# Will this change to a Trainium2 kernel pass its check?

The kernel runs 3 model parts in a row (tinystar, lstm, stablelm) on the 8 cores of one Trainium2 chip. It is written with Tile and Bass and kept as a source tree under src/, which a build step joins into one file. The check builds it, runs it in the instruction-level simulator with the race detector on, and compares the outputs with a reference. The source before the change passes.

## The change

~~~diff
--- a/src/duet.py
+++ b/src/duet.py
@@ -14,7 +14,7 @@
     def drive(self, i, quarters, step=(0, 1)):
         return lambda s: cell.drive(s, self.arena, self.c, self.ls, i, quarters, step)
     def second_drive(self, s):
-        s.pe.wait(s.dve, 2)
+        s.pe.wait(s.dve, s.dve.n)
         self.drive(0, range(4), (1,))(s)
     def by_step(self, n):
         return lambda s: s.give(("inputs", n // 2), s.dve, cell.by_step(s, s.dve, self.ls, n // 2, n % 2))
@@ -41,33 +41,31 @@
         low, high = (0, 1), (2, 3)
         return (
             (self.pump(2), self.second_drive, self.own_inputs(0), self.by_step(2), self.by_step(3), self.drive(1, low), self.turn(1)),
-            (self.pump(2), self.own_inputs(1), self.drive(1, high), self.turn(1)),
-            (self.pump(2), self.project(0), self.first_rows, self.by_step(4), self.by_step(5), self.drive(2, low), self.turn(1)),
-            (self.pump(2), self.own_inputs(2), self.drive(2, high), self.statistics, self.by_step(6), self.by_step(7), self.turn(1)),
-            (self.pump(2), self.own_inputs(3), self.turned, self.drive(3, low), self.turn(1)),
-            (self.pump(2), self.drive(3, high), self.qkv(0)),
-            (self.pump(2), self.qkv(1), self.project(1)),
-            (self.pump(2), self.qkv(2), self.project(2)),
+            (self.pump(2), self.own_inputs(1), self.drive(1, high), self.turn(3)),
+            (self.pump(2), self.project(0), self.first_rows, self.by_step(4), self.turn(3)),
+            (self.pump(2), self.by_step(5), self.own_inputs(2), self.drive(2, low), self.drive(2, high), self.statistics, self.turn(1)),
+            (self.pump(2), self.turned, self.by_step(6), self.turn(3)),
+            (self.pump(2), self.by_step(7), self.own_inputs(3), self.drive(3, low), self.drive(3, high), self.turn(1)),
+            (self.pump(2), self.qkv(0), self.project(1), self.turn(2)),
+            (self.pump(2), self.qkv(1), self.project(2), self.turn(2)),
         )
     def sends(self):
         ls, sl, gather = self.ls, self.sl, self.exchange.gather
         inputs = lambda n: lambda: start.send_inputs(ls, self.exchange, n)
-        tokens = lambda n: lambda: self.outputs.tokens(self.exchange, ls, n)
         rows = lambda i: lambda: self.outputs.rows(self.exchange, ls, i)
-        return ((inputs(4), inputs(5)), (inputs(6), inputs(7)), (lambda: gather(sl.x[:], ls.first[:]),), (tokens(0), tokens(1)),
-                (tokens(2), tokens(3), rows(0)), (tokens(4), tokens(5)), (tokens(6), tokens(7), rows(1)), (rows(2),))
+        return ((inputs(4),), (inputs(5),), (lambda: gather(sl.x[:], ls.first[:]), inputs(6)), (inputs(7),), (rows(0),), (), (rows(1),), (rows(2),))
     def run(self, x, outputs):
         self.outputs = outputs
         lanes, arena, c, ls, sl = self.lanes, self.arena, self.c, self.ls, self.sl
         start.turned(lanes, arena, c, ls, x, self.exchange)
         start.start_state(lanes, arena, c, ls)
-        with Section(lanes, "wait") as s:
-            self.keys.turn(s, 5)
         for n, (pieces, sends) in enumerate(zip(self.pieces(), self.sends())):
-            steps.run(lanes, arena, c, ls, n, self.exchange, pieces, sends)
+            steps.run(lanes, arena, c, ls, n, self.exchange, self.turn(3), pieces, sends)
             if n == 3:
                 norm.power(lanes, c, sl)
+        outputs.tokens(self.exchange, ls)
         with Section(lanes, "last_rows") as s:
+            self.qkv(2)(s)
             self.stream.pump(s, len(self.stream.loads) - self.stream.sent)
             self.keys.turn(s, 32 - self.keys.next)
             self.spread(s)
--- a/src/lstm/steps.py
+++ b/src/lstm/steps.py
@@ -1,14 +1,14 @@
 from src.common.order import Section
 from src.lstm import cell
-def run(lanes, arena, c, p, n, exchange, pieces, after):
+def run(lanes, arena, c, p, n, exchange, wait, pieces, after):
     i, t = divmod(n, 2)
     with Section(lanes, f"step{n}") as s:
         if n == 0:
             state = p.h0t
             first, ready = cell.back(s, arena, p, 0, 0, state)
-            for k in range(2):
-                cell.by_step(s, s.dve, p, 0, k)
-            s.pe.wait(s.dve, 1)
+            wait(s)
+            ready, _ = (cell.by_step(s, s.dve, p, 0, k) for k in range(2))
+            s.pe.wait(s.dve, ready)
             cell.drive(s, arena, c, p, 0, range(4), (0,))
             first = ready = s.pe.n
         else:
--- a/src/outputs.py
+++ b/src/outputs.py
@@ -1,7 +1,6 @@
 from src.common.types import BF16, P
 from src.lstm.config import SEQS, STEPS
 from src.tinystar.config import D
-PARTS = 8
 class Outputs:
     def __init__(self, nc, outs):
         self.nc, self.outs = nc, outs
@@ -9,9 +8,8 @@
         self.y1 = [nc.dram_tensor(f"y1all{i}", [SEQS, 8, 2 * P], BF16, addr_space="Shared") for i in range(STEPS // 2)]
     def buffers(self):
         return [self.y0[:, :, :], *(t[:, :, :] for t in self.y1)]
-    def tokens(self, exchange, ls, n):
-        cols = slice(n * D // PARTS, (n + 1) * D // PARTS)
-        exchange.gather(self.y0[:, :, cols], ls.y0[:, cols])
+    def tokens(self, exchange, ls):
+        exchange.gather(self.y0[:, :, :], ls.y0[:])
     def rows(self, exchange, ls, i):
         exchange.gather(self.y1[i][:, :, :], ls.y1[i][:].rearrange("b t u -> b (t u)"))
     def store(self, n):
--- a/src/schedule.py
+++ b/src/schedule.py
@@ -4,7 +4,7 @@
 from src.common.order import Lanes, Section
 from src.common.stream import Stream
 from src.duet import Duet
-from src.outputs import PARTS, Outputs
+from src.outputs import Outputs
 from src.lstm import load as lstm_load
 from src.lstm.config import STEPS
 from src.lstm.plan import Plan as LstmPlan
@@ -14,7 +14,7 @@
 from src.tinystar import layers as tinystar
 from src.tinystar import load as tinystar_load
 from src.tinystar.plan import Plan as TinystarPlan
-SENDS = 2 + STEPS + STEPS + 1 + PARTS + STEPS // 2 + 2 + 1
+SENDS = 2 + STEPS + STEPS + 1 + 1 + STEPS // 2 + 2 + 1
 def all_loads(ins, c, ts, ls, sl):
     first, second = tinystar_load.loads(ins, ts, 0), tinystar_load.loads(ins, ts, 1)
     halves = stablelm_load.cache(sl.keys, ins["stablelm_k_past"], 2)
@@ -22,6 +22,8 @@
     values = stablelm_load.cache(sl.values, ins["stablelm_v_past"], 2)
     w_q, w_k, w_v, w_o = stablelm_load.weights(ins, sl)
     slots = ts.slots.tensors
+    for load in values[12:14]:
+        load.over(sl.w[2])
     w_back, w_in, h0a, h0b, c0, *rest = lstm_load.loads(ins, c, ls)
     start = [c0.over(slots[6]), *rest, w_v.over(slots[6]), h0a.over(slots[0]), w_q.over(slots[0]), h0b.over(slots[1]), w_k.over(slots[1])]
     wkv, w_q1, w_o1 = second[:3]
--- a/src/stablelm/heads.py
+++ b/src/stablelm/heads.py
@@ -28,6 +28,7 @@
     for k in range(KT):
         nc.tensor.matmul(ps, lhsT=p.ht[:, k, :], rhs=p.w[n][:, k, :], start=k == 0, stop=False)
     k = s.pe.mark(nc.tensor.matmul(ps, lhsT=c.ones[:, 0:P], rhs=p.bias[:, cols], start=False, stop=True))
+    s.give(p.w[n].name, s.pe, k)
     lane, do = (s.dve, nc.vector.tensor_copy) if n % 2 else (s.act, nc.scalar.copy)
     lane.wait(s.pe, k)
     s.give(bank, lane, lane.mark(do(p.qkv[:, cols], ps)))
~~~

## Review

The diff calls over(sl.w[2]) on the existing loads values[12:14] in src/schedule.py and moves qkv(2), whose matmuls read w[2], to the last_rows section. Starting from that hunk: in what order do the loads stand, and what are the tensors around them placed over?

~~~text
$ cat -n src/schedule.py | sed -n '1,80p'
1	from src.common.arena import Arena
2	from src.common.consts import Consts
3	from src.common.exchange import Exchange
4	from src.common.order import Lanes, Section
5	from src.common.stream import Stream
6	from src.duet import Duet
7	from src.outputs import PARTS, Outputs
8	from src.lstm import load as lstm_load
9	from src.lstm.config import STEPS
10	from src.lstm.plan import Plan as LstmPlan
11	from src.stablelm import load as stablelm_load
12	from src.stablelm.keys import Keys
13	from src.stablelm.plan import Plan as StablelmPlan
14	from src.tinystar import layers as tinystar
15	from src.tinystar import load as tinystar_load
16	from src.tinystar.plan import Plan as TinystarPlan
17	SENDS = 2 + STEPS + STEPS + 1 + PARTS + STEPS // 2 + 2 + 1
18	def all_loads(ins, c, ts, ls, sl):
19	    first, second = tinystar_load.loads(ins, ts, 0), tinystar_load.loads(ins, ts, 1)
20	    halves = stablelm_load.cache(sl.keys, ins["stablelm_k_past"], 2)
21	    keys = [halves[i:i + 2] for i in range(0, len(halves), 2)]
22	    values = stablelm_load.cache(sl.values, ins["stablelm_v_past"], 2)
23	    w_q, w_k, w_v, w_o = stablelm_load.weights(ins, sl)
24	    slots = ts.slots.tensors
25	    w_back, w_in, h0a, h0b, c0, *rest = lstm_load.loads(ins, c, ls)
26	    start = [c0.over(slots[6]), *rest, w_v.over(slots[6]), h0a.over(slots[0]), w_q.over(slots[0]), h0b.over(slots[1]), w_k.over(slots[1])]
27	    wkv, w_q1, w_o1 = second[:3]
28	    return [*first, wkv, *keys[0], w_q1, w_o1, *second[3:9], w_back, w_in, *keys[1], *keys[2], *keys[3], *second[9:], *keys[4], *start,
29	            *(half for pair in keys[5:] for half in pair), *values, w_o]
30	def run(tc, ins, outs):
31	    nc = tc.nc
32	    arena, lanes = Arena(nc), Lanes(tc)
33	    ts, ls, sl = TinystarPlan(arena), LstmPlan(arena), StablelmPlan(arena)
34	    outputs = Outputs(nc, outs)
35	    c = Consts(lanes, arena)
36	    stream = Stream(lanes)
37	    stream.add(all_loads(ins, c, ts, ls, sl))
38	    keys = Keys(lanes, arena, c, sl)
39	    buffers = [*(t[:] for t in (*ts.kvall, *ls.xt, *ls.state, sl.x, *sl.mixall, sl.y2all)), *outputs.buffers()]
40	    vectors = lanes.dma("sl_vectors")
41	    with Exchange(tc, SENDS, buffers) as exchange:
42	        def between():
43	            with Section(lanes, "sl_small") as s:
44	                stablelm_load.small(s, ins, sl, vectors)
45	        def before_last():
46	            with Section(lanes, "sl_columns") as s:
47	                stablelm_load.columns(s, arena, c, sl, 4)
48	        tinystar.run(lanes, arena, c, ts, stream, exchange, ins, between, before_last, keys)
49	        Duet(lanes, arena, c, ls, sl, keys, stream, exchange).run(ts.x, outputs)
50	    nc.sync.dma_start(out=outs[2][:, :], in_=sl.y2all[:].rearrange("b r n -> b (r n)"))
~~~

The list opens with tinystar's loads, with pairs of key halves among the rest; then come start, the remaining key halves, values and w_o last. Some loads carry an .over call that names a further tensor. The call load.over and Stream(lanes) come from src/common/stream.py: what does over record, and how does pump wait?

~~~text
$ cat -n src/common/stream.py | sed -n '1,60p'
1	RING = 10
2	class Load:
3	    def __init__(self, tensor, *copies, run=None):
4	        self.tensor, self.copies, self.names, self.run = tensor, copies, [tensor.name], run
5	    def over(self, *tensors):
6	        self.names += [t.name for t in tensors]
7	        return self
8	class Slots:
9	    def __init__(self, tensors):
10	        self.tensors, self.put, self.got = tensors, 0, 0
11	    def free(self, s, *tensors):
12	        s.hand(s.pe, *tensors)
13	        for t in tensors:
14	            s.give(t.name, s.pe)
15	    def load(self, view):
16	        self.put += 1
17	        t = self.tensors[(self.put - 1) % len(self.tensors)]
18	        return Load(t, (t[:], view))
19	    def halves(self, low, high):
20	        load = self.load(low)
21	        half = load.tensor.shape[0] // 2
22	        return Load(load.tensor, (load.tensor[0:half], low), (load.tensor[half:], high))
23	    def take(self):
24	        self.got += 1
25	        return self.tensors[(self.got - 1) % len(self.tensors)]
26	class Stream:
27	    def __init__(self, lanes):
28	        self.lanes = lanes
29	        self.rings = [lanes.dma(f"ring{i}") for i in range(RING)]
30	        self.loads, self.sent = [], 0
31	    def add(self, loads):
32	        self.loads += loads
33	    def pump(self, s, n=1):
34	        for load in self.loads[self.sent:self.sent + n]:
35	            lane = self.rings[self.sent % RING]
36	            s.sp.wait(lane, lane.n)
37	            s.claim(s.sp, *load.names)
38	            for out, in_ in load.copies:
39	                s.load(lane, out, in_, run=load.run)
40	            s.hand(lane, load.tensor)
41	            s.arrivals.setdefault(load.tensor.name, []).append((lane, lane.n))
42	            self.sent += 1
~~~

The order of loads was shown; where values and w[2] lie was not. The import of StablelmPlan in src/schedule.py points to src/stablelm/plan.py: which bytes do values, w and the other tiles take, and which names share them?

~~~text
$ cat -n src/stablelm/plan.py | sed -n '1,60p'
1	from src.common.types import BF16, F32, P
2	from src.stablelm.config import BATCH, CHUNK, GROUPS, HALF, HEADS, KT, OWN, PER, ROT, RUN
3	KB = 1024
4	VALUES = (("ring", 18 * KB), ("ring", 27 * KB), ("ring", 36 * KB), ("ring", 45 * KB), ("raw", 0), ("ring", 0), ("ring", 54 * KB), ("raw", 8 * KB))
5	class Plan:
6	    def __init__(self, arena):
7	        const = arena.region("const", skip=14 * KB + 512)
8	        self.rows = const.take("sl_rows", [2 * KT, P], BF16)
9	        self.vec = const.take("sl_vec", [P, 2 * KT], F32)
10	        self.bias = const.take("sl_bias", [1, 3 * OWN], BF16)
11	        self.cs16 = const.take("sl_cs16", [P, 4, ROT], BF16)
12	        self.cs = const.take("sl_cs", [P, 4, ROT], F32)
13	        self.stack = const.take("sl_stack", [P, OWN // HEADS], BF16)
14	        self.place = const.take("sl_place", [P, PER], F32)
15	        self.quarter = const.take("sl_quarter", [P, GROUPS], F32)
16	        self.w = [arena.region("ring", skip=skip * KB).take(f"sl_w{n}", [P, KT, OWN], BF16) for n, skip in (("q", 0), ("k", 9), ("v", 54))]
17	        self.w_o = arena.region("ring", skip=9 * KB).take("sl_w_o", [P, KT, OWN], BF16)
18	        keys = arena.region("keys")
19	        self.keys = [keys.take(f"sl_k{i}", [P, CHUNK, RUN], BF16) for i in range(BATCH // CHUNK)]
20	        self.values = [arena.region(name, skip=skip).take(f"sl_v{i}", [P, CHUNK, RUN], BF16) for i, (name, skip) in enumerate(VALUES)]
21	        early = arena.region("act")
22	        self.x = early.take("sl_x", [P, 8, P], BF16)
23	        self.xown = early.take("sl_xown", [P, OWN], BF16)
24	        self.st = early.take("sl_st", [P, 2, 6], F32)
25	        self.mv = early.take("sl_mv", [P, 2], F32)
26	        self.rstd = early.take("sl_rstd", [P, 1], F32)
27	        self.stat = early.take("sl_stat", [P, 8, GROUPS], F32)
28	        early = arena.region("act", skip=3 * KB)
29	        self.qkv = early.take("sl_qkv", [P, 3 * OWN], F32)
30	        self.rot = early.take("sl_rot", [P, 2, 8 * 2 * ROT], F32)
31	        self.qd = early.take("sl_qd", [P, HEADS, P], BF16)
32	        self.qx = early.take("sl_qx", [P, 8, BATCH], BF16)
33	        self.xn = arena.region("act", skip=43904).take("sl_xn", [P, HALF], BF16)
34	        late = arena.region("act", skip=12 * KB)
35	        self.quarters = late.take("sl_quarters", [P, GROUPS, P], F32)
36	        self.turned = late.take("sl_turned", [P, GROUPS, P], F32)
37	        self.back = late.take("sl_back", [P, GROUPS, P], BF16)
38	        self.weights = late.take("sl_weights", [P, GROUPS, P], BF16)
39	        self.px = [late.take(f"sl_px{g}", [P, 2, 8, PER], BF16) for g in range(GROUPS)]
40	        self.y2all = late.take("sl_y2all", [P, 8, OWN], BF16)
41	        self.ht = arena.region("act", skip=26112).take("sl_ht", [P, KT, P], BF16)
42	        late = arena.region("act", skip=26112)
43	        self.m1 = late.take("sl_m1", [P, HEADS, P], BF16)
44	        self.mix32 = late.take("sl_mix32", [P, OWN], F32)
45	        self.mixb = late.take("sl_mixb", [P, OWN], BF16)
46	        self.mixt = [late.take(f"sl_mixt{i}", [P, 2, P // 2], BF16) for i in range(2)]
47	        self.y2 = late.take("sl_y2", [P, OWN], BF16)
48	        self.conv = late.take("sl_conv", [P, 2, P], F32)
49	        self.mixall = [late.take(f"sl_mixall{i}", [P, 8, 2, P // 2], BF16) for i in range(2)]
~~~

The order of loads was shown, not how the pieces use them. The diff hunks of src/duet.py rearrange turns and qkv and leave pump(2) at the head of each step's pieces: what do pump, turn, qkv, own_inputs and run do?

~~~text
$ cat -n src/duet.py | sed -n '1,80p'
1	from src.common import norm
2	from src.common.order import Section
3	from src.lstm import cell, project, start, steps
4	from src.stablelm import attend, heads, load, output
5	class Duet:
6	    def __init__(self, lanes, arena, c, ls, sl, keys, stream, exchange):
7	        self.lanes, self.arena, self.c, self.ls, self.sl, self.stream, self.exchange = lanes, arena, c, ls, sl, stream, exchange
8	        self.keys = keys
9	        self.own = [lanes.dma(f"own{i}") for i in range(5)]
10	    def turn(self, n):
11	        return lambda s: self.keys.turn(s, n)
12	    def pump(self, n):
13	        return lambda s: self.stream.pump(s, n)
14	    def drive(self, i, quarters, step=(0, 1)):
15	        return lambda s: cell.drive(s, self.arena, self.c, self.ls, i, quarters, step)
16	    def second_drive(self, s):
17	        s.pe.wait(s.dve, 2)
18	        self.drive(0, range(4), (1,))(s)
19	    def by_step(self, n):
20	        return lambda s: s.give(("inputs", n // 2), s.dve, cell.by_step(s, s.dve, self.ls, n // 2, n % 2))
21	    def own_inputs(self, i):
22	        def piece(s):
23	            s.sp.wait(s.dve, s.dve.n)
24	            project.own_columns(s, self.c, self.ls, i, self.own[i])
25	        return piece
26	    def project(self, i):
27	        return lambda s: project.pair(s, self.arena, self.c, self.ls, i, 7)
28	    def first_rows(self, s):
29	        project.first_rows(s, self.arena, self.c, self.ls, 6)
30	    def statistics(self, s):
31	        heads.statistics(s, self.sl)
32	        load.own_input(s, self.c, self.sl, self.own[4])
33	    def turned(self, s):
34	        heads.turned(s, self.arena, self.c, self.sl)
35	    def qkv(self, part):
36	        return lambda s: heads.project(s, self.arena, self.c, self.sl, part)
37	    def spread(self, s):
38	        n = heads.rotate(s, self.sl)
39	        heads.spread(s, self.arena, self.c, self.sl, n)
40	    def pieces(self):
41	        low, high = (0, 1), (2, 3)
42	        return (
43	            (self.pump(2), self.second_drive, self.own_inputs(0), self.by_step(2), self.by_step(3), self.drive(1, low), self.turn(1)),
44	            (self.pump(2), self.own_inputs(1), self.drive(1, high), self.turn(1)),
45	            (self.pump(2), self.project(0), self.first_rows, self.by_step(4), self.by_step(5), self.drive(2, low), self.turn(1)),
46	            (self.pump(2), self.own_inputs(2), self.drive(2, high), self.statistics, self.by_step(6), self.by_step(7), self.turn(1)),
47	            (self.pump(2), self.own_inputs(3), self.turned, self.drive(3, low), self.turn(1)),
48	            (self.pump(2), self.drive(3, high), self.qkv(0)),
49	            (self.pump(2), self.qkv(1), self.project(1)),
50	            (self.pump(2), self.qkv(2), self.project(2)),
51	        )
52	    def sends(self):
53	        ls, sl, gather = self.ls, self.sl, self.exchange.gather
54	        inputs = lambda n: lambda: start.send_inputs(ls, self.exchange, n)
55	        tokens = lambda n: lambda: self.outputs.tokens(self.exchange, ls, n)
56	        rows = lambda i: lambda: self.outputs.rows(self.exchange, ls, i)
57	        return ((inputs(4), inputs(5)), (inputs(6), inputs(7)), (lambda: gather(sl.x[:], ls.first[:]),), (tokens(0), tokens(1)),
58	                (tokens(2), tokens(3), rows(0)), (tokens(4), tokens(5)), (tokens(6), tokens(7), rows(1)), (rows(2),))
59	    def run(self, x, outputs):
60	        self.outputs = outputs
61	        lanes, arena, c, ls, sl = self.lanes, self.arena, self.c, self.ls, self.sl
62	        start.turned(lanes, arena, c, ls, x, self.exchange)
63	        start.start_state(lanes, arena, c, ls)
64	        with Section(lanes, "wait") as s:
65	            self.keys.turn(s, 5)
66	        for n, (pieces, sends) in enumerate(zip(self.pieces(), self.sends())):
67	            steps.run(lanes, arena, c, ls, n, self.exchange, pieces, sends)
68	            if n == 3:
69	                norm.power(lanes, c, sl)
70	        with Section(lanes, "last_rows") as s:
71	            self.stream.pump(s, len(self.stream.loads) - self.stream.sent)
72	            self.keys.turn(s, 32 - self.keys.next)
73	            self.spread(s)
74	            self.project(3)(s)
75	        outputs.rows(self.exchange, ls, 3)
76	        outputs.store(0)
77	        with Section(lanes, "decode") as s:
78	            d = attend.Decode(s, arena, c, sl)
79	            d.prepare()
80	            for g in range(4):
~~~

The records were shown: over appends names, pump claims them at issue, and w[2] is sl_wv at ring 54 KB, the base of sl_v6 too. Section and Lanes come from src/common/order.py: what do claim, hand, give and wait do?

~~~text
$ cat -n src/common/order.py | sed -n '1,80p'
1	class Lane:
2	    def __init__(self, engine, sem):
3	        self.engine, self.sem, self.n, self.seen = engine, sem, 0, {}
4	    def mark(self, inst, by=1):
5	        inst.then_inc(self.sem, by)
6	        self.n += by
7	        return self.n
8	    def wait(self, other, n):
9	        if n > self.seen.get(other, 0):
10	            self.engine.wait_ge(other.sem, n)
11	            self.seen[other] = n
12	    def wait_self(self):
13	        self.wait(self, self.n)
14	class Lanes:
15	    def __init__(self, tc):
16	        nc = tc.nc
17	        self.tc, self.nc = tc, nc
18	        self.pe = Lane(nc.tensor, tc.alloc_semaphore("lane_pe"))
19	        self.act = Lane(nc.scalar, tc.alloc_semaphore("lane_act"))
20	        self.dve = Lane(nc.vector, tc.alloc_semaphore("lane_dve"))
21	        self.pool = Lane(nc.gpsimd, tc.alloc_semaphore("lane_pool"))
22	        self.sp = Lane(nc.sync, None)
23	        self.dmas = []
24	    def dma(self, name):
25	        lane = Lane(None, self.tc.alloc_semaphore(name))
26	        self.dmas.append(lane)
27	        return lane
28	class Section:
29	    def __init__(self, lanes, name):
30	        self.lanes, self.name, self.keys, self.credits, self.arrivals = lanes, name, {}, {}, {}
31	        self.ends, self.hands = {}, []
32	        self.pe, self.act, self.dve, self.pool, self.sp = lanes.pe, lanes.act, lanes.dve, lanes.pool, lanes.sp
33	    def _all(self):
34	        return [self.pe, self.act, self.dve, self.pool, self.sp, *self.lanes.dmas]
35	    def __enter__(self):
36	        for lane in self._all():
37	            lane.n, lane.seen = 0, {}
38	        self.guard = self.lanes.tc.tile_critical(name=self.name, done=self.keys)
39	        self.guard.__enter__()
40	        return self
41	    def done(self, lane, *tensors):
42	        self.ends.setdefault(lane, {}).update((t.name, t) for t in tensors)
43	    def hand(self, lane, *tensors, skip=0):
44	        self.hands.append((lane, lane.n + skip, tensors))
45	    def give(self, what, lane, n=None):
46	        self.credits.setdefault(what, []).append((lane, lane.n if n is None else n))
47	    def claim(self, lane, *what):
48	        for one in what:
49	            for other, n in self.credits.pop(one, ()):
50	                lane.wait(other, n)
51	    def arrived(self, lane, tensor):
52	        for dma, n in self.arrivals.get(tensor.name, ()):
53	            lane.wait(dma, n)
54	    def load(self, lane, out, in_, *tensors, engine=None, run=None):
55	        cap = {"max_dma_last_dim": run} if run else {}
56	        n = lane.mark((engine or self.lanes.nc.sync).dma_start(out=out, in_=in_, **cap), 16)
57	        if tensors:
58	            self.done(lane, *tensors)
59	        return n
60	    def __exit__(self, *args):
61	        if args[0] is None:
62	            for lane, n, tensors in self.hands:
63	                self.keys.setdefault((lane.sem, min(n, lane.n)), []).extend(t[:] for t in tensors)
64	            for lane in self._all():
65	                if lane.n:
66	                    self.keys.setdefault((lane.sem, lane.n), []).extend(t[:] for t in self.ends.get(lane, {}).values())
67	        return self.guard.__exit__(*args)
~~~

The plan puts sl_ht at act 26112 and sl_qkv at act 3 KB. The hunk of src/stablelm/heads.py adds s.give for p.w[n]: what do project, turned and rotate wait on and touch, and which PSUM bank?

~~~text
$ cat -n src/stablelm/heads.py | sed -n '1,75p'
1	from src.common import norm
2	from src.common.types import P, Act, Alu, Axis
3	from src.stablelm.config import BATCH, E, EPS, GROUPS, HALF, HEADS, KT, OWN, PER, ROT
4	def halves(p):
5	    x = p.x[:].rearrange("b r n -> b (r n)")
6	    return [x[:, h * 512:(h + 1) * 512] for h in range(2)]
7	def statistics(s, p):
8	    norm.stats(s, halves(p), p, EPS)
9	    s.done(s.dve, p.x)
10	def turned(s, arena, c, p):
11	    ready = [norm.centre(s, p.xn[:, h * 512:(h + 1) * 512], x, p) for h, x in enumerate(halves(p))]
12	    s.done(s.dve, p.mv, p.rstd, p.xn, p.x)
13	    for h, lane in enumerate((s.dve, s.act)):
14	        ps = arena.bank16(6 + h)
15	        n = norm.turn(s, c, 6 + h, ps, [p.xn[:, k * P:(k + 1) * P] for k in range(4 * h, 4 * h + 4)], ready[h])
16	        lane.wait(s.pe, n)
17	        for k in (*range(4 * h, 4 * h + 4), *range(8 + 4 * h, 12 + 4 * h)):
18	            i = k % 4
19	            norm.scale(s, lane, p.ht[:, k, :], ps[:, i * P:(i + 1) * P], p.vec[:, k:k + 1], p.vec[:, KT + k:KT + k + 1])
20	        s.give(6 + h, lane)
21	        s.done(lane, p.ht, p.vec, arena.pairs[3])
22	    s.done(s.pe, p.xn, c.ident, arena.pairs[3])
23	def project(s, arena, c, p, n):
24	    nc = s.lanes.nc
25	    bank, cols = 6 + n % 2, slice(n * OWN, (n + 1) * OWN)
26	    s.claim(s.pe, bank)
27	    ps = arena.bank(bank)[:, 0:OWN]
28	    for k in range(KT):
29	        nc.tensor.matmul(ps, lhsT=p.ht[:, k, :], rhs=p.w[n][:, k, :], start=k == 0, stop=False)
30	    k = s.pe.mark(nc.tensor.matmul(ps, lhsT=c.ones[:, 0:P], rhs=p.bias[:, cols], start=False, stop=True))
31	    lane, do = (s.dve, nc.vector.tensor_copy) if n % 2 else (s.act, nc.scalar.copy)
32	    lane.wait(s.pe, k)
33	    s.give(bank, lane, lane.mark(do(p.qkv[:, cols], ps)))
34	    s.done(s.pe, p.ht, p.w[n], p.bias, c.ones, arena.pairs[3])
35	    s.done(lane, p.qkv, arena.pairs[3])
36	def rotate(s, p):
37	    nc = s.lanes.nc
38	    x = p.qkv[:, 0:2 * OWN].rearrange("p (h t r) -> p h t r", h=2 * HEADS, r=ROT)[:, :, 0:2, :]
39	    a, b = (p.rot[:, i, :].rearrange("p (h t r) -> p h t r", t=2, r=ROT) for i in range(2))
40	    s.dve.mark(nc.vector.tensor_tensor(a, x, p.cs[:, 0:2, :].unsqueeze(1).to_broadcast([P, 2 * HEADS, 2, ROT]), Alu.mult))
41	    for t in range(2):
42	        one = p.cs[:, 2 + t:3 + t, :].to_broadcast([P, 2 * HEADS, ROT])
43	        s.dve.mark(nc.vector.tensor_tensor(b[:, :, t, :], x[:, :, 1 - t, :], one, Alu.mult))
44	    s.dve.wait_self()
45	    n = s.dve.mark(nc.vector.tensor_tensor(x, a, b, Alu.add))
46	    s.dve.wait_self()
47	    q, k = p.qkv[:, 0:OWN], p.qkv[:, OWN:2 * OWN]
48	    s.dve.mark(nc.vector.tensor_tensor(k, q, k, Alu.mult))
49	    s.dve.wait_self()
50	    s.dve.mark(nc.vector.tensor_reduce(p.stat[:, 7, :], k.rearrange("p (h e) -> p h e", e=E), axis=Axis.X, op=Alu.add))
51	    s.act.wait(s.dve, n)
52	    for t in range(2):
53	        n = s.act.mark(nc.scalar.copy(p.qd[:, :, t * E:(t + 1) * E], q.rearrange("p (h e) -> p h e", e=E)))
54	    s.done(s.dve, p.qkv, p.rot, p.cs)
55	    s.done(s.act, p.qkv, p.qd)
56	    return n
57	def regroup(s, p, ps, values, out, picks, rows=slice(0, P)):
58	    nc, n = s.lanes.nc, rows.stop - rows.start
59	    spread = p.conv[:, picks, 0:n].rearrange("p (c j) -> p c j", j=PER)
60	    cols = n // PER
61	    first = rows.start // PER
62	    wide = values[:, first:first + cols].unsqueeze(2).to_broadcast([P, cols, PER])
63	    k = s.dve.mark(nc.vector.tensor_tensor(spread, wide, p.place[:].unsqueeze(1).to_broadcast([P, cols, PER]), Alu.mult))
64	    s.pe.wait(s.dve, k)
65	    k = s.pe.mark(nc.tensor.matmul(ps[rows, 0:GROUPS], lhsT=p.conv[:, picks, 0:n], rhs=p.quarter[:], start=True, stop=True))
66	    s.dve.wait(s.pe, k)
67	    k = s.dve.mark(nc.vector.tensor_copy(out[rows], ps[rows, 0:GROUPS]))
68	    s.done(s.pe, p.conv, p.quarter)
69	    s.done(s.dve, p.conv, p.place, p.stat)
70	    return k
71	def spread(s, arena, c, p, ready):
72	    nc = s.lanes.nc
73	    n = s.dve.mark(nc.vector.memset(p.qx[:], 0.0))
74	    s.pe.wait(s.act, ready)
75	    for u, (lane, do) in enumerate(((s.dve, nc.vector.tensor_copy), (s.act, nc.scalar.copy))):
~~~

The duet pieces call keys.turn with counts that the diff changes, and the turn of section wait gives way to one inside step 0, after cell.back and ahead of by_step. src/schedule.py imports Keys from src/stablelm/keys.py: what does turn wait on, which engine and bank does it use?

~~~text
$ cat -n src/stablelm/keys.py | sed -n '1,60p'
1	from src.common.types import P
2	from src.stablelm.config import CHUNK
3	BLOCK = 4
4	class Keys:
5	    def __init__(self, lanes, arena, c, p):
6	        self.nc, self.arena, self.c, self.p = lanes.nc, arena, c, p
7	        self.next, self.section, self.copied = 0, None, {}
8	    def turn(self, s, n, lanes=None):
9	        if self.section is not s:
10	            self.section, self.copied = s, {}
11	        nc, lanes = self.nc, lanes or (s.dve, s.act)
12	        for q in range(self.next, self.next + n):
13	            at, ps = q * BLOCK % CHUNK, self.arena.bank16(4 + q % 2)
14	            tensor = self.p.keys[q * BLOCK // CHUNK]
15	            block = tensor[:, at:at + BLOCK, :].rearrange("p b n -> p (b n)")
16	            lane = lanes[q % len(lanes)]
17	            s.arrived(s.pe, tensor)
18	            s.claim(s.pe, 4 + q % 2)
19	            if q - 2 in self.copied:
20	                s.pe.wait(*self.copied[q - 2])
21	            for i in range(8):
22	                last = nc.tensor.transpose(ps[:, i * P:(i + 1) * P], block[:, i * P:(i + 1) * P], self.c.ident[:])
23	            k = s.pe.mark(last)
24	            lane.wait(s.pe, k)
25	            self.copied[q] = (lane, lane.mark((nc.scalar.copy if lane is s.act else nc.vector.tensor_copy)(block, ps)))
26	            s.give(4 + q % 2, *self.copied[q])
27	            s.done(s.pe, tensor, self.c.ident, self.arena.pairs[2])
28	            s.done(lane, tensor, self.arena.pairs[2])
29	        self.next += n
~~~

Those pieces run inside steps.run, whose hunk replaces a literal count by ready. The hunk of src/lstm/steps.py: where do pieces sit between the step's own work, and what do waits and ready mean for every n?

~~~text
$ cat -n src/lstm/steps.py | sed -n '1,50p'
1	from src.common.order import Section
2	from src.lstm import cell
3	def run(lanes, arena, c, p, n, exchange, pieces, after):
4	    i, t = divmod(n, 2)
5	    with Section(lanes, f"step{n}") as s:
6	        if n == 0:
7	            state = p.h0t
8	            first, ready = cell.back(s, arena, p, 0, 0, state)
9	            for k in range(2):
10	                cell.by_step(s, s.dve, p, 0, k)
11	            s.pe.wait(s.dve, 1)
12	            cell.drive(s, arena, c, p, 0, range(4), (0,))
13	            first = ready = s.pe.n
14	        else:
15	            state = p.state[(n - 1) // 2]
16	            first, ready = cell.back(s, arena, p, i, t, state[:, (n - 1) % 2])
17	        s.done(s.pe, state)
18	        cell.advance(s, arena, p, i, t, ready)
19	        s.sp.wait(s.pe, first)
20	        for piece in pieces:
21	            piece(s)
22	    exchange.gather(p.state[i][:, t], p.send[t][:])
23	    for piece in after:
24	        piece()
~~~

The duet file shows by_step giving the inputs names and drive called by pieces. The hunk of src/lstm/steps.py imports cell: what do by_step, drive and back read, write, claim and wait for, with by_step(5) now after later pieces?

~~~text
$ cat -n src/lstm/cell.py | sed -n '1,80p'
1	from src.common.types import P, Act, Alu
2	from src.lstm.config import CELL, FORGET, FT, IN, KT, OUT, PER, PITCH, SEQS
3	def gates_of(arena, i):
4	    return arena.bank(2 * (i % 2), 2)
5	def fold(s, p):
6	    both = p.w_in[:, 0:2, :]
7	    s.dve.mark(s.lanes.nc.vector.tensor_tensor(both, both, p.w_in[:, FT:KT, :], Alu.add))
8	    s.done(s.dve, p.w_in)
9	def by_step(s, lane, p, i, t):
10	    src = p.xt[2 * i + t]
11	    view = src[:].rearrange("p r (f b) -> p f b r", f=FT)
12	    do = {s.dve: s.lanes.nc.vector.tensor_copy, s.act: s.lanes.nc.scalar.copy, s.pool: s.lanes.nc.gpsimd.tensor_copy}[lane]
13	    n = lane.mark(do(p.xs[i][:, t].rearrange("p f (b r) -> p f b r", r=8), view))
14	    s.done(lane, p.xs[i], src)
15	    return n
16	def drive(s, arena, c, p, i, quarters, steps=(0, 1)):
17	    nc, gates = s.lanes.nc, gates_of(arena, i)
18	    s.claim(s.pe, ("inputs", i), ("gates", i % 2))
19	    for q in quarters:
20	        out = gates[:, q * PITCH + steps[0] * SEQS:q * PITCH + (steps[-1] + 1) * SEQS]
21	        for k in range(FT):
22	            nc.tensor.matmul(out, lhsT=p.w_in[:, k, q * P:(q + 1) * P], rhs=p.xs[i][:, steps[0]:steps[-1] + 1, k, :], start=i > 0 and q % 2 == 0 and k == 0, stop=False,
23	                             skip_group_check=True)
24	        last = nc.tensor.matmul(out, lhsT=p.b_in[:, q * P:(q + 1) * P], rhs=c.ones[:, 0:len(steps) * SEQS], start=False, stop=False,
25	                                skip_group_check=True)
26	    s.pe.mark(last)
27	    s.done(s.pe, p.w_in, p.b_in, p.xs[i], c.ones, arena.pairs[i % 2])
28	def back(s, arena, p, i, t, state):
29	    nc, gates = s.lanes.nc, gates_of(arena, i)
30	    for q in (IN, FORGET, OUT, CELL):
31	        at = q * PITCH + t * SEQS
32	        for k in range(KT):
33	            last = nc.tensor.matmul(gates[:, at:at + SEQS], lhsT=p.w_back[:, k, q * P:(q + 1) * P], rhs=state[:, k, :], start=i + t == 0 and q % 2 == 0 and k == 0,
34	                                    stop=k == KT - 1, skip_group_check=True)
35	            if q == IN and k == 0:
36	                first = s.pe.mark(last)
37	    s.done(s.pe, p.w_back, arena.pairs[i % 2])
38	    return first, s.pe.mark(last)
39	def advance(s, arena, p, i, t, ready):
40	    nc, gates = s.lanes.nc, gates_of(arena, i)
41	    view = gates.rearrange("p (q n) -> p q n", n=PITCH)[:, :, t * SEQS:(t + 1) * SEQS]
42	    old, new = p.cell[t], p.cell[1 - t]
43	    s.act.wait(s.pe, ready)
44	    sig = s.act.mark(nc.scalar.activation(p.gate[:, 0:3, :], view[:, 0:3, :], Act.Sigmoid))
45	    tan = s.act.mark(nc.scalar.activation(p.gate[:, CELL, :], view[:, CELL, :], Act.Tanh))
46	    s.give(("gates", i % 2), s.act, tan)
47	    s.hand(s.act, arena.pairs[i % 2])
48	    s.dve.wait(s.act, sig)
49	    s.dve.mark(nc.vector.tensor_tensor(p.prod[:, 1, :], p.gate[:, FORGET, :], old[:], Alu.mult))
50	    s.dve.wait(s.act, tan)
51	    s.dve.mark(nc.vector.tensor_tensor(p.prod[:, 0, :], p.gate[:, IN, :], p.gate[:, CELL, :], Alu.mult))
52	    s.dve.wait_self()
53	    n = s.dve.mark(nc.vector.tensor_tensor(new[:], p.prod[:, 0, :], p.prod[:, 1, :], Alu.add))
54	    s.act.wait(s.dve, n)
55	    n = s.act.mark(nc.scalar.activation(p.prod[:, 0, :], new[:], Act.Tanh))
56	    s.dve.wait(s.act, n)
57	    s.hand(s.act, p.gate, p.prod, new)
58	    s.dve.mark(nc.vector.tensor_tensor(p.send[t][:], p.gate[:, OUT, :], p.prod[:, 0, :], Alu.mult))
59	    s.hand(s.dve, p.send[t])
60	    s.hand(s.dve, p.gate, p.prod, *p.cell, skip=1)
~~~

The gates of drive(1), drive(2) and drive(3) lie in the pair that back does not use in their steps, by cell.py 3-4; drive(0) shares back's pair in step 0. Open: sl_v5 over sl_wq and sl_v6 over sl_wv, sl_ht's longer life, ls.y0's later gather, bank 6 against spread, and 32 key turns. From Stream.pump and Keys.turn: which calls consume loads and turns before Duet, and where does ls.y0 appear?

~~~text
$ grep -rnE '\.pump\(|\.turn\(|\by0\b|region\("act"|, PER = |^CHUNK|^(BATCH|HEADS|OWN|KT|RUN|SEQS|D|STEPS)\b|"ring"|"raw"' src
src/duet.py:11:        return lambda s: self.keys.turn(s, n)
src/duet.py:13:        return lambda s: self.stream.pump(s, n)
src/duet.py:43:            (self.pump(2), self.second_drive, self.own_inputs(0), self.by_step(2), self.by_step(3), self.drive(1, low), self.turn(1)),
src/duet.py:44:            (self.pump(2), self.own_inputs(1), self.drive(1, high), self.turn(1)),
src/duet.py:45:            (self.pump(2), self.project(0), self.first_rows, self.by_step(4), self.by_step(5), self.drive(2, low), self.turn(1)),
src/duet.py:46:            (self.pump(2), self.own_inputs(2), self.drive(2, high), self.statistics, self.by_step(6), self.by_step(7), self.turn(1)),
src/duet.py:47:            (self.pump(2), self.own_inputs(3), self.turned, self.drive(3, low), self.turn(1)),
src/duet.py:48:            (self.pump(2), self.drive(3, high), self.qkv(0)),
src/duet.py:49:            (self.pump(2), self.qkv(1), self.project(1)),
src/duet.py:50:            (self.pump(2), self.qkv(2), self.project(2)),
src/duet.py:65:            self.keys.turn(s, 5)
src/duet.py:71:            self.stream.pump(s, len(self.stream.loads) - self.stream.sent)
src/duet.py:72:            self.keys.turn(s, 32 - self.keys.next)
src/outputs.py:8:        self.y0 = nc.dram_tensor("y0all", [P, 8, D], BF16, addr_space="Shared")
src/outputs.py:11:        return [self.y0[:, :, :], *(t[:, :, :] for t in self.y1)]
src/outputs.py:14:        exchange.gather(self.y0[:, :, cols], ls.y0[:, cols])
src/outputs.py:19:            self.nc.sync.dma_start(out=self.outs[0].rearrange("(i c) d -> i c d", c=8), in_=self.y0[:, :, :])
src/tinystar/config.py:3:KT = D // 128
src/tinystar/config.py:9:GROUPS, PER = 3, 4
src/tinystar/start.py:33:    gap = arena.region("act", skip=36 * 1024).take("gap", [P, 2 * P], F32)
src/tinystar/start.py:39:        stream.pump(s, 2)
src/tinystar/project.py:12:        n = norm.turn(s, c, 6 + h, ps, [p.xn[:, k::KT] for k in range(3 * h, 3 * h + 3)], ready)
src/tinystar/project.py:57:            cached.turn(s, 3, (s.act,))
src/tinystar/project.py:64:            cached.turn(s, 1)
src/tinystar/plan.py:6:        act = arena.region("act")
src/tinystar/plan.py:10:        act = arena.region("act", skip=12 * 1024)
src/tinystar/plan.py:33:        late = arena.region("act", skip=43904)
src/tinystar/plan.py:40:        ring = arena.region("ring")
src/tinystar/ffn.py:50:        stream.pump(s, loads[0])
src/tinystar/ffn.py:57:            cached.turn(s, 3, (s.act,))
src/tinystar/ffn.py:64:        stream.pump(s, loads[1])
src/tinystar/attend.py:140:        stream.pump(s, loads)
src/tinystar/attend.py:150:                a.turn(g, j)
src/tinystar/out.py:7:def round_tokens(lanes, p, y0):
src/tinystar/out.py:10:        s.act.mark(nc.scalar.copy(y0[:, 0:HALF], p.x[0][:]))
src/tinystar/out.py:11:        s.dve.mark(nc.vector.tensor_copy(y0[:, HALF:D], p.x[1][:]))
src/tinystar/out.py:12:        s.done(s.act, p.x[0], y0)
src/tinystar/out.py:13:        s.done(s.dve, p.x[1], y0)
src/common/arena.py:7:    "ring": (17 * KB + 47616, 63 * KB),
src/common/arena.py:8:    "raw": (80 * KB + 47616, 16 * KB),
(71 lines in all)
~~~

Pump and turn calls were listed, though not how often tinystar's run, so the starting key number stays open; round_tokens in tinystar/out.py writes the y0 that it is given, and the address of ls.y0 and spread's banks were not shown. From heads.py 71-75, called after qkv(2) in last_rows: which banks and tiles does spread use, and does it claim bank 6?

~~~text
$ cat -n src/stablelm/heads.py | sed -n '71,110p'
71	def spread(s, arena, c, p, ready):
72	    nc = s.lanes.nc
73	    n = s.dve.mark(nc.vector.memset(p.qx[:], 0.0))
74	    s.pe.wait(s.act, ready)
75	    for u, (lane, do) in enumerate(((s.dve, nc.vector.tensor_copy), (s.act, nc.scalar.copy))):
76	        ps = arena.bank16(6 + u)
77	        s.claim(s.pe, 6 + u)
78	        for i in range(2):
79	            last = nc.tensor.transpose(ps[:, i * P:(i + 1) * P], p.qd[:, 2 * u + i, :], c.ident[:])
80	        k = s.pe.mark(last)
81	        lane.wait(s.pe, k)
82	        lane.wait(s.dve, n)
83	        src = ps[:, 0:2 * P].rearrange("p (h b) -> p h b", b=BATCH)
84	        out = p.qx[:].rearrange("p (h s) b -> p s h b", s=2)
85	        for t in range(2):
86	            rows = slice(t * E, (t + 1) * E)
87	            lane.mark(do(out[rows, t, 2 * u:2 * u + 2], src[rows]))
88	        s.give(6 + u, lane)
89	        s.done(lane, p.qx, arena.pairs[3])
90	    s.claim(s.pe, 6)
91	    s.dve.wait_self()
92	    s.give(6, s.dve, regroup(s, p, arena.bank(6), p.stat[:, 7, :], p.stat[:, 0, :], 0))
93	    s.done(s.pe, p.qd, c.ident, arena.pairs[3])
~~~

Spread claims 6 and 7 for s.pe at lines 77 and 90, and DVE waits for the transposes at 81 before regroup writes sl_conv, so PE order covers qkv(2). From LstmPlan in src/schedule.py: where do y0, xt, xs and y1 lie, and does anything share raw, act or ring bytes with values and sl_ht?

~~~text
$ cat -n src/lstm/plan.py | sed -n '1,60p'
1	from src.common.types import BF16, F32, P
2	from src.lstm.config import FT, HID, KT, PER, SEQS, STEPS
3	class Plan:
4	    def __init__(self, arena):
5	        early = arena.region("act", skip=3072)
6	        self.xt = [early.take(f"ls_xt{n}", [P, 8, FT * PER], BF16) for n in range(STEPS)]
7	        act = arena.region("act", skip=12 * 1024)
8	        self.state = [act.take(f"ls_state{i}", [P, 2, KT, SEQS], BF16) for i in range(4)]
9	        self.h0t = act.take("ls_h0t", [P, KT, SEQS], BF16)
10	        self.xs = [act.take(f"ls_xs{i}", [P, 2, FT, SEQS], BF16) for i in range(4)]
11	        self.xown = act.take("ls_xown", [P, STEPS, SEQS], BF16)
12	        self.send = [act.take(f"ls_send{i}", [P, SEQS], BF16) for i in range(2)]
13	        self.cell = [act.take(f"ls_cell{i}", [P, SEQS], F32) for i in range(2)]
14	        self.gate = act.take("ls_gate", [P, 4, SEQS], F32)
15	        self.prod = act.take("ls_prod", [P, 2, SEQS], F32)
16	        self.xsend = act.take("ls_xsend", [P, STEPS, FT, PER], BF16)
17	        self.yt = act.take("ls_yt", [P, 2, SEQS], BF16)
18	        self.y1 = [act.take(f"ls_y1{i}", [SEQS, 2, P], BF16) for i in range(4)]
19	        self.y0 = arena.region("act", skip=46080).take("y0", [P, FT * P], BF16)
20	        const = arena.region("const", skip=11 * 1024)
21	        self.w_own = const.take("ls_w_own", [P, KT, P], BF16)
22	        self.b_in = const.take("ls_b_in", [1, 4 * P], BF16)
23	        self.b_own = const.take("ls_b_own", [P, 1], F32)
24	        raw = arena.region("raw")
25	        self.w_in = raw.take("ls_w_in", [P, KT, 4 * P], BF16)
26	        self.w_back = raw.take("ls_w_back", [P, KT, 4 * P], BF16)
27	        self.h0 = [arena.region("ring", skip=(8 + 9 * i) * 1024).take(f"ls_h0{i}", [SEQS, HID // 2], BF16) for i in range(2)]
28	        late = arena.region("ring", skip=62 * 1024)
29	        self.c0 = late.take("ls_c0", [SEQS, P], BF16)
30	        self.b_row = late.take("ls_b_row", [1, P], BF16)
31	        self.first = late.take("ls_first", [P, P], BF16)
~~~

The plan puts y0 at act 46080 and starts xt at act 3072, where sl_qkv also starts; w_in and w_back lie in raw, which sl_v4 and sl_v7 reuse. Reads of xt end in step 5 with by_step(7), before qkv(0) in step 6. Left open: tinystar's number of key turns and the internals of Exchange. What does the check report?

## Verdict

1. The change moves qkv(0) to step 6, qkv(1) to step 7, qkv(2) to last_rows, delays inputs and sends y0 whole after step 7.
2. sl_v6 and sl_wv both start at ring 54 KB (plan.py 4, 16). Section order separated them before; now qkv(2) and the pump share last_rows. The diff's give and load.over make stream.py 37 claim the last matmul's PE count before the DMA; the second half follows on the same SP engine.
3. sl_v5 shares ring 0 with sl_wq. Pumps per step are unchanged, and the passing source read sl_wv in step 7, so values[12] likely came after all 16 step loads; values[10] then comes in step 7 or later, after qkv(0).
4. sl_ht now lives into last_rows, where sl_conv, in the same act region, may overlap it. DVE waits for PE transposes issued after qkv(2) (heads.py 81) before regroup writes.
5. Bank 6: qkv(2) gives it, spread claims it (lines 77, 90).
6. sl_qkv starts where xt starts; by_step(7) in step 5 precedes qkv(0). drive(2) and drive(3) use the gate pair that back leaves free.
7. Step 0 waits use returned counts and dve.n, so the turn's increments do no harm.
8. Open: the starting key number (19 more must fit in 32) and Exchange's handling of one y0 send; both likely hold. The most weight lies on step 2, which is closed.

Forecast: passes.

## The check

~~~text
tile_stack_tinystar_lstm_stablelm.py: 33 modules, 1515 lines
Relative error of output 0 in the simulator: 4.693e-03
Relative error of output 1 in the simulator: 4.977e-03
Relative error of output 2 in the simulator: 6.113e-03
1 passed
~~~

## What the pass rests on

The check passed, with relative errors 4.693e-03, 4.977e-03 and 6.113e-03 on the three outputs. The change rests most on the credit that project gives for sl_wv, which pump claims for values[12]. Does the check still pass without that give?

The give in heads.project hands the PE count of the last matmul of qkv(2) to the credit named sl_wv, and pump in last_rows claims it before the DMA of sl_v6, which starts at the same ring 54 KB. Without the give, claim finds no credit, and nothing within the section orders the load after the PE reads. The DMA write and the matmul reads of sl_wv should then be unordered.

~~~diff
--- a/src/stablelm/heads.py
+++ b/src/stablelm/heads.py
@@ -28,7 +28,6 @@
     for k in range(KT):
         nc.tensor.matmul(ps, lhsT=p.ht[:, k, :], rhs=p.w[n][:, k, :], start=k == 0, stop=False)
     k = s.pe.mark(nc.tensor.matmul(ps, lhsT=c.ones[:, 0:P], rhs=p.bias[:, cols], start=False, stop=True))
-    s.give(p.w[n].name, s.pe, k)
     lane, do = (s.dve, nc.vector.tensor_copy) if n % 2 else (s.act, nc.scalar.copy)
     lane.wait(s.pe, k)
     s.give(bank, lane, lane.mark(do(p.qkv[:, cols], ps)))
~~~

The check likely fails with a data race from the race detector, between the DMA that writes sl_v6 and the PE matmuls of qkv(2) that read sl_wv in section last_rows.

~~~text
tile_stack_tinystar_lstm_stablelm.py: 33 modules, 1514 lines
E   concourse.bass_interp.WorkerRaceCondition: Worker process crashed during simulation: 1 (exit code 1), 2 (exit code 1), 3 (exit code 1), 4 (exit code 1), 5 (exit code 1), 6 (exit code 1), 7 (exit code 1), 8 (exit code 1)
E   Worker 1 raised bass_rust.RaceCondition: Single-core race (core 0)
E   WRITE(timed_kernel/sl_v6_205) without proper synchronization with prior op READ(timed_kernel/sl_wv_189) which is PE instruction #1611, but this WRITE is only synchronized with PE instructions through #1536. The current op is SDMA packets on HWDGE queue of SP (qSPDynamicHW) engines 0,1,2,3,4,5,6,7,8,9,10,11,12,13,14,15 (#105 on engine 0).
E   Prior Instruction I-3173 :  PE Matmult wait:S[lane_pe]>=249 out=[dt.float32@banks67_set:[[1024, 128], [1, 256]]] in=[dt.bfloat16@timed_kernel/sl_wv_189_set:[[4096, 128], [1, 256]], dt.bfloat16@timed_kernel/sl_ht_227_set:[[2048, 128], [1, 128]]] start_tensor_calc=True stop_tensor_calc=False tile_size=(128, 128) tile_position=(0, 0)  layer=timed_kernel
E   Current Instruction I-3194 :  SP DMACopy wait:S[ring1]>=112 out=[dt.bfloat16@timed_kernel/sl_v6_205_set:[[4096, 128], [256, 8], [1, 256]]] in=[dt.bfloat16@stablelm_v_past_set+3145728:[[256, 128], [32768, 8], [1, 256]]] queue=qSPDynamicHW mode=Copy oob_is_err=True cce_op=AluOpType.bypass single_packet=False ant_dge_precooked=True  update:S[ring1]+=16 layer=timed_kernel
E   Prior READ AP: PhysicalAccessPattern(ap=[[4096, 128], [1, 256]], offset=0, dtype=dt.bfloat16, dynamic_ap_info=None, memref='timed_kernel/sl_wv_189', memsetref='timed_kernel/sl_wv_189_set', shape_register=None, bass_ap=None)
E   Current WRITE AP: PhysicalAccessPattern(ap=[[4096, 128], [256, 8], [1, 256]], offset=0, dtype=dt.bfloat16, dynamic_ap_info=None, memref='timed_kernel/sl_v6_205', memsetref='timed_kernel/sl_v6_205_set', shape_register=None, bass_ap=None)
E   Shadow view of prior READ:1799
E   Shadow view of current WRITE:1809
E   Prior Instruction Traceback:
E     File "test_sim_stack_tinystar_lstm_stablelm.py", line 1161, in test_tile_stack_tinystar_lstm_stablelm
E       _rtest()
E     File "test_sim_stack_tinystar_lstm_stablelm.py", line 867, in test_tile_stack_tinystar_lstm_stablelm
E       _ret = tile_stack_tinystar_lstm_stablelm_kernel(tc, ins, outs)
E     File "src/main.py:9, in tile_stack_tinystar_lstm_stablelm_kernel
E       schedule__run(tc, ins, outs)
E     File "src/schedule.py:51, in schedule__run
E       duet__Duet(lanes, arena, c, ls, sl, keys, stream, exchange).run(ts.x, outputs)
E     File "src/duet.py:68, in run
E       self.qkv(2)(s)
E     File "src/duet.py:36, in <lambda>
E       return lambda s: stablelm_heads__project(s, self.arena, self.c, self.sl, part)
E     File "src/stablelm/heads.py:29, in stablelm_heads__project
E       nc.tensor.matmul(ps, lhsT=p.ht[:, k, :], rhs=p.w[n][:, k, :], start=k == 0, stop=False)
E   Current Instruction Traceback:
E     File "test_sim_stack_tinystar_lstm_stablelm.py", line 1161, in test_tile_stack_tinystar_lstm_stablelm
E       _rtest()
E     File "test_sim_stack_tinystar_lstm_stablelm.py", line 867, in test_tile_stack_tinystar_lstm_stablelm
E       _ret = tile_stack_tinystar_lstm_stablelm_kernel(tc, ins, outs)
E     File "src/main.py:9, in tile_stack_tinystar_lstm_stablelm_kernel
E       schedule__run(tc, ins, outs)
E     File "src/schedule.py:51, in schedule__run
E       duet__Duet(lanes, arena, c, ls, sl, keys, stream, exchange).run(ts.x, outputs)
E     File "src/duet.py:69, in run
E       self.stream.pump(s, len(self.stream.loads) - self.stream.sent)
E     File "src/common/stream.py:39, in pump
E       s.load(lane, out, in_, run=load.run)
E     File "src/common/order.py:56, in load
E       n = lane.mark((engine or self.lanes.nc.sync).dma_start(out=out, in_=in_, **cap), 16)
E   caused by RuntimeError: in instruction I-3194: OpDebugInfo(OpDebugInfoData { op_name: None, tensorizer_id: None, filename: Some("tile_stack_tinystar_lstm_stablelm.py"), lineno: Some(105), bass_funcname: Some("common_order__Section.load"), kernel_name: Some("test_tile_stack_tinystar_lstm_stablelm:timed_kernel"), 
E   (The other workers' errors are in this exception's `raised`, and on stderr.)
1 failed
~~~

## Why

In the changed kernel, section last_rows in src/duet.py runs qkv(2), whose PE matmuls read sl_wv, and then pumps the two loads of sl_v6; both tiles start at ring 54 KB in src/stablelm/plan.py. The give in src/stablelm/heads.py records the lane_pe count of the last matmul under sl_wv's name, load.over in src/schedule.py adds that name to both loads, and the claim in src/common/stream.py makes SP wait for the count before the first. With that give removed, the check raised RaceCondition: the write of sl_v6 against a matmul's read of sl_wv. The runs do not isolate the change's other moves.

In these versions, the load of sl_v6 held with qkv(2) in an earlier section or behind a claimed PE count, and failed in the same section without that count.

Read before the verdict: src/schedule.py:1-80, src/common/stream.py:1-60, src/stablelm/plan.py:1-60, src/duet.py:1-80, src/common/order.py:1-80, src/stablelm/heads.py:1-75, src/stablelm/keys.py:1-60, src/lstm/steps.py:1-50, src/lstm/cell.py:1-80, src/stablelm/heads.py:71-110, src/lstm/plan.py:1-60.
